# Will this change to a Trainium2 kernel pass its check?

The kernel runs 3 model parts in a row (gptneo, yuan, nllbd) on the 8 cores of one Trainium2 chip. It is written with Tile and Bass and kept as a source tree under src/, which a build step joins into one file. The check builds it, runs it in the instruction-level simulator with the race detector on, and compares the outputs with a reference. The source before the change passes.

## The change

~~~diff
--- a/src/common/bias.py
+++ b/src/common/bias.py
@@ -1,4 +1,5 @@
 def make(k):
+    k.pool.wait_ge(k.sem["qkv_pe"], 3)
     k.pool.tensor_copy(
         k.at["pick"][:, :, :], k.at["ident"][0:8, 0:8].unsqueeze(2).broadcast_to([8, 8, 128])
     ).then_inc(k.sem["pick"], 1)
--- a/src/gptneo/finish.py
+++ b/src/gptneo/finish.py
@@ -10,28 +10,27 @@
     for r in range(8):
         mm = k.pe.matmul(acc, at["perm"][:, :], at["parts"][:, r, :], start=False, stop=r == 7)
     mm.then_inc(sem["sum_pe"], 1)
-    k.act.wait_ge(sem["sum_pe"], 1)
-    k.act.activation(at["y0"][:, :], acc, ACT.Copy).then_inc(sem["sum_act"], 1)
-    k.act.wait_ge(sem["sum_act"], 1)
+    k.dve.wait_ge(sem["sum_pe"], 1)
+    k.dve.tensor_copy(at["y0"][:, :], acc).then_inc(sem["sum_dve"], 1)
+    k.act.wait_ge(sem["sum_dve"], 1)
     k.act.activation(
         at["y0sq"][:, :], at["y0"][:, :], ACT.Square, accum_out=at["msg0"][:, 128:129]
     ).then_inc(sem["sum_act"], 1)
-    k.pe.wait_ge(sem["sum_act"], 1)
+    k.pe.wait_ge(sem["sum_dve"], 1)
     for i in range(2):
         k.pe.transpose(
             k.bank16(5)[:, i * 128 : i * 128 + 128], at["y0"][:, i::2], at["ident"][:, :]
         ).then_inc(sem["sum_pe"], 1)
     k.dve.wait_ge(sem["small"], 16 * SMALL)
     k.dve.tensor_copy(at["g_next32"][:, :], at["g_next"][:, :]).then_inc(sem["sum_dve"], 1)
-    k.dve.wait_ge(sem["sum_dve"], 1)
+    k.dve.wait_ge(sem["sum_dve"], 2)
     k.dve.wait_ge(sem["sum_pe"], 3)
     for i in range(2):
         k.dve.tensor_scalar(
             at["msg0"][:, i * 64 : i * 64 + 64].bitcast(BF16), k.bank16(5)[:, i * 128 : i * 128 + 128],
             at["g_next32"][:, i : i + 1], None, op0=OP.mult,
         ).then_inc(sem["sum_dve"], 1)
-    k.pool.wait_ge(sem["sum_act"], 2)
-    k.pool.wait_ge(sem["sum_dve"], 3)
+    k.pool.wait_ge(sem["sum_act"], 1)
+    k.pool.wait_ge(sem["sum_dve"], 4)
     exchange.gather(k, at["msgs0"][:, :, :], at["msg0"][:, :], "got_y0t")
-    exchange.gather(k, at["y0_all"][:, :, :], at["y0"][:, :], "got_y0")
 
--- a/src/nllbd/load.py
+++ b/src/nllbd/load.py
@@ -17,11 +17,12 @@
     return out + [(k.at[n][:, :, :], tiles(k, n), None) for n in ("w_ck", "w_cv")]
 def loads(k):
     out = [(k.at["w_att"][:, i, :, :], tiles(k, n), ("sc_pe", 2)) for i, n in enumerate(("w_q", "w_k", "w_v", "w_cq"))]
+    quiet = ("got_y1", 16)
     for i, n in enumerate(("w_o", "w_co")):
         src = k.ins[f"nllbd_{n}"][:, :].rearrange("(t p) n -> p t n", p=128)
-        out += [(k.at["w_out"][:, i, t, :], src[:, t, :], None) for t in range(8)]
+        out += [(k.at["w_out"][:, i, t, :], src[:, t, :], quiet) for t in range(8)]
     up = tiles(k, "w_up")
-    out += [(k.at["w_up3"][:, t : t + 2, :], up[:, t : t + 2, :], None) for t in (0, 2, 4, 6)]
+    out += [(k.at["w_up3"][:, t : t + 2, :], up[:, t : t + 2, :], ("got_mix3", 16)) for t in (0, 2, 4, 6)]
     down = k.ins["nllbd_w_down"][:, :].rearrange("(t p) n -> p t n", p=128)
     return out + [(k.at["w_down3"][:, t, :], down[:, t, :], None) for t in range(4)]
 
--- a/src/nllbd/memory.py
+++ b/src/nllbd/memory.py
@@ -8,14 +8,15 @@
         k.pe.wait_ge(sem[f"ring{i % RING}"], LOAD * (i // RING + 1))
     k.pe.wait_ge(sem["small3"], 16 * SMALL)
     k.pe.wait_ge(sem["pick"], 1)
-    k.pe.wait_ge(sem["kt_act"], 16)
-    k.pe.wait_ge(sem["kt_dve"], 16)
+    k.pe.wait_ge(sem["soft_act0"], 2)
+    k.pe.wait_ge(sem["soft_act1"], 2)
+    k.pe.wait_ge(sem["soft_dve0"], 8)
     for a in range(3):
         if a == 2:
             k.pe.wait_ge(sem["mem_act"], 1)
-        pe.transposes(k, 6 + a % 2, [at["mem"][:, a, t::8] for t in range(8)]).then_inc(sem["mem_pe"], 1)
+        pe.transposes(k, a % 2, [at["mem"][:, a, t::8] for t in range(8)]).then_inc(sem["mem_pe"], 1)
         out = at["memt"][:, :, a * 128 : a * 128 + 128]
-        tile = k.bank16(6 + a % 2).rearrange("p (t n) -> p t n", t=8)
+        tile = k.bank16(a % 2).rearrange("p (t n) -> p t n", t=8)
         if a % 2:
             k.dve.wait_ge(sem["mem_pe"], a + 1)
             k.dve.tensor_copy(out, tile).then_inc(sem["mem_dve"], 1)
@@ -25,7 +26,7 @@
     k.pe.wait_ge(sem["mem_act"], 2)
     k.pe.wait_ge(sem["mem_dve"], 1)
     everything = slice(0, 128)
-    keys = k.bank[5][:, 0:384]
+    keys = k.bank[4][:, 0:384]
     pe.chain(k, keys, [(at["w_ck"][:, t, :], at["memt"][:, t, :]) for t in range(8)], stop=False, skip_group_check=True)
     for a in range(3):
         row = bias.along_partitions(k, at["own3"], 4, everything)
@@ -34,12 +35,12 @@
     for a in range(3):
         pairs = [(at["memt"][:, t, a * 128 : a * 128 + 128], at["w_cv"][:, t, :]) for t in range(8)]
         pairs.append(bias.along_columns(k, at["own3"], 5, everything))
-        mm = pe.chain(k, k.bank[7][:, a * 128 : a * 128 + 128], pairs)
+        mm = pe.chain(k, k.bank[5][:, a * 128 : a * 128 + 128], pairs)
     mm.then_inc(sem["mem_pe"], 1)
     k.act.wait_ge(sem["mem_pe"], 4)
     k.act.activation(at["kct"][:, :], keys, ACT.Copy).then_inc(sem["mem_act"], 1)
     k.dve.wait_ge(sem["mem_pe"], 5)
-    k.dve.tensor_copy(at["vc"][:, :], k.bank[7][:, 0:384]).then_inc(sem["mem_dve"], 1)
+    k.dve.tensor_copy(at["vc"][:, :], k.bank[5][:, 0:384]).then_inc(sem["mem_dve"], 1)
     k.dve.wait_ge(sem["small3"], 16 * SMALL)
     k.dve.tensor_copy(at["gb3f"][:, :, :], at["gb3"][:, :, :]).then_inc(sem["mem_dve"], 1)
 
--- a/src/schedule.py
+++ b/src/schedule.py
@@ -17,30 +17,32 @@
 def gptneo_layer(k):
     stream.batch(k, "rows", load.rows(k), k.act)
     stream.batch(k, "small", load.small(k), k.act)
-    stream.batch(k, "cos", yuan_load.small(k), k.act)
-    stream.batch(k, "small3", nllbd_load.small(k), k.act)
     loads = load.loads(k) + yuan_load.projections(k) + yuan_load.keys(k) + nllbd_load.memory(k)
     stream.feed(k, 0, loads + yuan_load.values(k) + nllbd_load.loads(k))
     consts.make(k)
     norm.emit(k)
+    stream.batch(k, "cos", yuan_load.small(k), k.pool)
+    stream.batch(k, "small3", nllbd_load.small(k), k.pool)
     consts.later(k)
     up.emit(k)
     down.emit(k)
-    keys.emit(k, 0, 8)
     finish.emit(k)
 def yuan_layer(k):
-    keys.emit(k, 8, 16)
     project.emit(k)
     rotate.emit(k)
-    keys.emit(k, 16, 32)
-    k.pool.wait_ge(k.sem["qkv_pe"], 3)
     bias.make(k)
     consts.causal(k, nllbd.NEG)
-    scores.emit(k, 0)
-    scores.emit(k, 1)
+    stream.batch(k, "w_o", yuan_load.w_o(k), k.pool)
+    exchange.gather(k, k.at["y0_all"][:, :, :], k.at["y0"][:, :], "got_y0")
+    for n in range(34):
+        if n < 32:
+            keys.emit(k, n)
+        if n >= 2:
+            scores.emit(k, n - 2)
+        if n == 20:
+            soft.emit(k, 0)
+    soft.emit(k, 1)
     memory.emit(k)
-    soft.emit(k, 0)
-    soft.emit(k, 1)
     for h in range(2):
         values.emit(k, h)
     output.emit(k)
--- a/src/yuan/keys.py
+++ b/src/yuan/keys.py
@@ -1,19 +1,18 @@
 from src.common import pe
 from src.common.names import ACT, LOAD, RING
-from src.yuan import config, load
-def emit(k, first, last):
-    at, sem = k.at, k.sem
-    for n in range(first, last):
-        i = config.KEY_LOADS + n
-        k.pe.wait_ge(sem[f"ring{i % RING}"], LOAD * (i // RING + 1))
-        k.pe.wait_ge(sem["kt_dve" if n % 2 else "kt_act"], n // 2)
-        tiles = [at["kv"][:, n, r * 128 : r * 128 + 128] for r in range(8)]
-        pe.transposes(k, 6 + n % 2, tiles).then_inc(sem["kt_pe"], 1)
-        if n % 2:
-            k.dve.wait_ge(sem["kt_pe"], n + 1)
-            k.dve.tensor_copy(at["kt"][:, n, :], k.bank16(7)).then_inc(sem["kt_dve"], 1)
-        else:
-            k.act.wait_ge(sem["kt_pe"], n + 1)
-            k.act.activation(at["kt"][:, n, :], k.bank16(6), ACT.Copy).then_inc(sem["kt_act"], 1)
-            load.w_o(k, n // 2)
+from src.yuan import config
+def emit(k, n):
+    at, sem, i = k.at, k.sem, config.KEY_LOADS + n
+    k.pe.wait_ge(sem[f"ring{i % RING}"], LOAD * (i // RING + 1))
+    k.pe.wait_ge(sem["kt_dve" if n % 2 else "kt_act"], n // 2)
+    tiles = [at["kv"][:, n, r * 128 : r * 128 + 128] for r in range(8)]
+    pe.transposes(k, 6 + n % 2, tiles).then_inc(sem["kt_pe"], 1)
+    out = at["kt"][:, n, :].rearrange("p (f r c) -> p f r c", f=8, r=8)
+    tile = k.bank16(6 + n % 2).rearrange("p (r c f) -> p f r c", f=8, r=8)
+    if n % 2:
+        k.dve.wait_ge(sem["kt_pe"], n + 1)
+        k.dve.tensor_copy(out, tile).then_inc(sem["kt_dve"], 1)
+    else:
+        k.act.wait_ge(sem["kt_pe"], n + 1)
+        k.act.activation(out, tile, ACT.Copy).then_inc(sem["kt_act"], 1)
 
--- a/src/yuan/load.py
+++ b/src/yuan/load.py
@@ -19,6 +19,7 @@
         (k.at["cos"][:, 64:128], k.ins["yuan_cos"][0:1, :].partition_broadcast(128)),
         (k.at["sin"][:, :], k.ins["yuan_sin"][0:1, :].partition_broadcast(128)),
     ]
-def w_o(k, t):
-    k.act.dma_start(k.at["w_o"][:, t, :], k.ins["yuan_w_o"][t * 128 : t * 128 + 128, :]).then_inc(k.sem["w_o"], 16)
+def w_o(k):
+    src = k.ins["yuan_w_o"][:, :].rearrange("(t p) n -> p t n", p=128)
+    return [(k.at["w_o"][:, t : t + 4, :], src[:, t : t + 4, :]) for t in (0, 4, 8, 12)]
 
--- a/src/yuan/output.py
+++ b/src/yuan/output.py
@@ -4,9 +4,9 @@
     at, sem = k.at, k.sem
     k.pool.wait_ge(sem["mix_act"], 2)
     exchange.gather(k, at["mixes"][:, :, :], at["mixt"][:, :], "got_mix")
-    k.pe.wait_ge(sem["w_o"], 16 * 16)
+    k.pe.wait_ge(sem["w_o"], 16 * 4)
     k.pe.wait_ge(sem["qkv_act"], 1)
-    acc = k.bank[4][:, 0:256]
+    acc = k.bank[0][:, 0:256]
     k.pe.matmul(acc, at["unperm"][:, :], at["y0"][:, :], start=True, stop=False)
     k.pe.wait_ge(sem["got_mix"], exchange.ALL)
     for t in range(16):
--- a/src/yuan/scores.py
+++ b/src/yuan/scores.py
@@ -1,16 +1,17 @@
 from src.yuan import rotate
-def emit(k, h):
-    at, sem = k.at, k.sem
-    k.pe.wait_ge(sem["rot_dve"], rotate.SPREAD)
-    k.pe.wait_ge(sem["kt_act"], 8 * h + 8)
-    k.pe.wait_ge(sem["kt_dve"], 8 * h + 8)
-    for m in range(32):
-        block = at["kt"][:, 16 * h + m // 2, :].rearrange("p (r c) -> p r c", r=8)
+def emit(k, n):
+    at, sem, h, g = k.at, k.sem, n // 16, n % 16
+    if n == 0:
+        k.pe.wait_ge(sem["rot_dve"], rotate.SPREAD)
+    k.pe.wait_ge(sem["kt_dve" if n % 2 else "kt_act"], n // 2 + 1)
+    for m in (2 * g, 2 * g + 1):
         for j in range(4):
+            f = 2 * j + m % 2
             mm = k.pe.matmul(
-                k.bank[h][32 * j : 32 * j + 32, 0:128].rearrange("p (r c) -> p r c", r=8),
-                at["spread"][:, 4 * h + j, m * 32 : m * 32 + 32], block[:, :, 2 * j + m % 2 :: 8],
+                k.bank[h][32 * j : 32 * j + 32, 0:128],
+                at["spread"][:, 4 * h + j, m * 32 : m * 32 + 32], at["kt"][:, n, f * 128 : f * 128 + 128],
                 start=m == 0, stop=m == 31, tile_position=(0, 32 * j),
             )
-    mm.then_inc(sem["sc_pe"], 1)
+    if g == 15:
+        mm.then_inc(sem["sc_pe"], 1)
 
~~~

## Review

The diff moves memory and output onto other PSUM banks: keys to bank 4, values to bank 5, transposes to banks 0 and 1, the output sum to bank 0. Which files name a PSUM bank, with which numbers, across src/?

~~~text
$ grep -rnE 'bank(16)?[\[(]|bank(16)? =|def bank|pe\.transposes\(' src
src/gptneo/down.py:13:                k.bank[n][:, :], at["hidt"][:, j, :], at["w_down"][:, j, n * 512 : n * 512 + 512],
src/gptneo/down.py:22:            k.act.activation(out, k.bank[n][:, :], ACT.Copy).then_inc(sem["down_act"], 1)
src/gptneo/down.py:25:            k.dve.tensor_copy(out, k.bank[n][:, :]).then_inc(sem["down_dve"], 1)
src/gptneo/norm.py:13:    k.pe.transpose(k.bank16(4)[:, 0:32], at["gb_rows"][:, :], at["ident"][0:32, 0:32]).then_inc(sem["n1_pe"], 1)
src/gptneo/norm.py:15:    k.dve.tensor_copy(at["gb"][:, :], k.bank16(4)[:, 0:32]).then_inc(sem["n1_dve"], 1)
src/gptneo/norm.py:20:            k.bank16(t // 4)[:, t % 4 * 128 : t % 4 * 128 + 128], at["h"][:, t * 128 : t * 128 + 128], at["ident"][:, :]
src/gptneo/norm.py:30:            out, tile = at["ht"][:, t, :], k.bank16(q)[:, t % 4 * 128 : t % 4 * 128 + 128]
src/gptneo/up.py:15:                k.bank[4 + j // 4][:, j % 4 * 128 : j % 4 * 128 + 128],
src/gptneo/up.py:22:            k.bank[4 + j // 4][:, j % 4 * 128 : j % 4 * 128 + 128],
src/gptneo/up.py:31:            at["hidt"][:, 4 * half : 4 * half + 4, :], k.bank[4 + half][:, :].rearrange("p (j n) -> p j n", j=4),
src/gptneo/finish.py:6:    acc = k.bank[4][:, 0:256]
src/gptneo/finish.py:22:            k.bank16(5)[:, i * 128 : i * 128 + 128], at["y0"][:, i::2], at["ident"][:, :]
src/gptneo/finish.py:30:            at["msg0"][:, i * 64 : i * 64 + 64].bitcast(BF16), k.bank16(5)[:, i * 128 : i * 128 + 128],
src/nllbd/norm.py:13:        pe.transposes(k, 6 + half, tiles).then_inc(sem["ln_pe"], 1)
src/nllbd/norm.py:19:        out, tile = at["ht3"][:, t, :], k.bank16(6 + t // 4)[:, t % 4 * 128 : t % 4 * 128 + 128]
src/nllbd/mlp.py:12:                k.bank[0][:, j * 128 : j * 128 + 128], at["w_up3"][:, t, j * 128 : j * 128 + 128], at["ht3"][:, t, :],
src/nllbd/mlp.py:17:            k, k.bank[0][:, j * 128 : j * 128 + 128], [bias.along_partitions(k, at["up3"], j, slice(0, 128))],
src/nllbd/mlp.py:22:    k.act.activation(at["hidt3"][:, :], k.bank[0][:, :], ACT.Relu).then_inc(sem["mlp_act"], 1)
src/nllbd/mlp.py:28:        pe.chain(k, k.bank[2 + n][:, :], pairs).then_inc(sem["mlp_pe"], 1)
src/nllbd/mlp.py:31:    k.act.activation(part[:, 0:512], k.bank[2][:, :], ACT.Copy).then_inc(sem["mlp_act"], 1)
src/nllbd/mlp.py:33:    k.dve.tensor_copy(part[:, 512:1024], k.bank[3][:, :]).then_inc(sem["mlp_dve"], 1)
src/nllbd/project.py:7:    out = k.bank[0][:, place * 128 : place * 128 + 128]
src/nllbd/project.py:20:    pe.chain(k, k.bank[1][:, 0:128], pairs).then_inc(sem["proj_pe"], 1)
src/nllbd/project.py:22:    k.act.activation(at["qkt"][:, :], k.bank[0][:, 0:256], ACT.Copy).then_inc(sem["proj_act"], 1)
src/nllbd/project.py:24:    k.dve.tensor_copy(at["v3"][:, :], k.bank[1][:, 0:128]).then_inc(sem["proj_dve"], 1)
src/nllbd/project.py:28:    k.act.activation(k.at["qct"][:, :], k.bank[0][:, 0:128], ACT.Copy).then_inc(k.sem["proj_act"], 1)
src/nllbd/merge.py:10:        pe.chain(k, k.bank[4 + n][:, :], pairs, stop=False)
src/nllbd/merge.py:17:            mm = pe.chain(k, k.bank[4 + n][:, :], [pair], start=False, stop=t == 7)
src/nllbd/merge.py:24:            k.act.activation(out[:, cols], k.bank[4][:, :], ACT.Copy).then_inc(sem["merge"], 1)
src/nllbd/merge.py:27:            k.dve.tensor_copy(out[:, cols], k.bank[5][:, :]).then_inc(sem["merge"], 1)
src/nllbd/merge.py:30:            k.dve.tensor_tensor(out[:, cols], k.bank[4 + n][:, :], x[:, cols], OP.add).then_inc(sem["merge"], 1)
src/nllbd/memory.py:16:        pe.transposes(k, 6 + a % 2, [at["mem"][:, a, t::8] for t in range(8)]).then_inc(sem["mem_pe"], 1)
src/nllbd/memory.py:18:        tile = k.bank16(6 + a % 2).rearrange("p (t n) -> p t n", t=8)
src/nllbd/memory.py:28:    keys = k.bank[5][:, 0:384]
src/nllbd/memory.py:37:        mm = pe.chain(k, k.bank[7][:, a * 128 : a * 128 + 128], pairs)
src/nllbd/memory.py:42:    k.dve.tensor_copy(at["vc"][:, :], k.bank[7][:, 0:384]).then_inc(sem["mem_dve"], 1)
src/nllbd/finish.py:11:    acc = k.bank[1][:, 0:128]
src/nllbd/attend.py:10:        mm = pe.chain(k, k.bank[2 + h][:, 0:keys], [(qt[rows, :], kt[rows, :])], stop=u == 1, tile_position=(64 * h, 0))
src/nllbd/attend.py:12:            mm = pe.chain(k, k.bank[2 + h][:, 0:keys], [(at["ident"][:, :], at["causal"][:, :])], start=False)
src/nllbd/attend.py:17:        scores = k.bank[2 + h][:, 0:keys]
(68 lines in all)
~~~

The grep printed 40 of 68 lines, so the bank list is incomplete, with yuan's lines likely among the missing ones. The schedule hunk reorders keys, scores, soft and memory and adds loads on k.pool. In what order does src/schedule.py emit soft, memory.emit and the stages after them?

~~~text
$ cat -n src/schedule.py | sed -n '1,75p'
1	from src.common import bias, consts, exchange, stream
2	from src.gptneo import down, finish, load, norm, up
3	from src.nllbd import attend, memory, merge, mlp, project as nllbd_project
4	from src.nllbd import config as nllbd
5	from src.nllbd import finish as nllbd_finish
6	from src.nllbd import load as nllbd_load
7	from src.nllbd import norm as nllbd_norm
8	from src.yuan import keys, output, project, rotate, scores, soft, values
9	from src.yuan import load as yuan_load
10	def store(k):
11	    flat = [k.at[f"y{i}_all"][:, :, :].rearrange("p a c -> p (a c)") for i in range(3)]
12	    rows = k.outs[0][:, :].rearrange("(g j i) c -> j g i c", j=4, i=2)
13	    for j in range(4):
14	        k.act.dma_start(rows[j, :, :, :], flat[0][32 * j : 32 * j + 32, :])
15	    k.sp.dma_start(k.outs[2][:, :], flat[2])
16	    k.sp.dma_start(k.outs[1][:, :], flat[1])
17	def gptneo_layer(k):
18	    stream.batch(k, "rows", load.rows(k), k.act)
19	    stream.batch(k, "small", load.small(k), k.act)
20	    stream.batch(k, "cos", yuan_load.small(k), k.act)
21	    stream.batch(k, "small3", nllbd_load.small(k), k.act)
22	    loads = load.loads(k) + yuan_load.projections(k) + yuan_load.keys(k) + nllbd_load.memory(k)
23	    stream.feed(k, 0, loads + yuan_load.values(k) + nllbd_load.loads(k))
24	    consts.make(k)
25	    norm.emit(k)
26	    consts.later(k)
27	    up.emit(k)
28	    down.emit(k)
29	    keys.emit(k, 0, 8)
30	    finish.emit(k)
31	def yuan_layer(k):
32	    keys.emit(k, 8, 16)
33	    project.emit(k)
34	    rotate.emit(k)
35	    keys.emit(k, 16, 32)
36	    k.pool.wait_ge(k.sem["qkv_pe"], 3)
37	    bias.make(k)
38	    consts.causal(k, nllbd.NEG)
39	    scores.emit(k, 0)
40	    scores.emit(k, 1)
41	    memory.emit(k)
42	    soft.emit(k, 0)
43	    soft.emit(k, 1)
44	    for h in range(2):
45	        values.emit(k, h)
46	    output.emit(k)
47	def nllbd_layer(k):
48	    at, sem = k.at, k.sem
49	    x = at["y1_all"][:, 0:4, :].rearrange("p a c -> p (a c)")
50	    k.dve.wait_ge(sem["got_y1"], exchange.ALL)
51	    k.pe.wait_ge(sem["got_y1"], exchange.ALL)
52	    k.pe.wait_ge(sem["causal"], 2)
53	    nllbd_norm.emit(k, 0, x)
54	    nllbd_project.own(k)
55	    k.pe.wait_ge(sem["proj_act"], 1)
56	    k.pe.wait_ge(sem["proj_dve"], 1)
57	    attend.emit(k, 0, at["qkt"][:, 0:128], at["qkt"][:, 128:256], [at["v3"]], at["mixt3"][:, :], at["mixes3"][:, :, :], "got_mix3")
58	    merge.emit(k, 0, at["mixes3"], "got_mix3", x, at["x2"])
59	    nllbd_norm.emit(k, 1, at["x2"])
60	    nllbd_project.cross(k)
61	    k.pe.wait_ge(sem["proj_act"], 2)
62	    vc = [at["vc"][:, j * 128 : j * 128 + 128] for j in range(3)]
63	    attend.emit(k, 1, at["qct"][:, :], at["kct"][:, :], vc, at["mixtc"][:, :], at["mixesc"][:, :, :], "got_mixc")
64	    merge.emit(k, 1, at["mixesc"], "got_mixc", at["x2"], at["x3"])
65	    nllbd_finish.own_columns(k)
66	    nllbd_norm.emit(k, 2, at["x3"])
67	    mlp.up(k)
68	    mlp.down(k)
69	    nllbd_finish.emit(k)
70	def run(k):
71	    with k.tc.tile_critical(name="layers"):
72	        gptneo_layer(k)
73	        yuan_layer(k)
74	        nllbd_layer(k)
75	        k.pool.wait_ge(k.sem["sent"], 9 * exchange.SENT)
~~~

The bank grep left the yuan and common lines unprinted. The hunks of memory.py and output.py put work in banks 0, 1, 4 and 5, and scores.py writes bank[h]. Which lines in src/yuan name a bank, wait on a semaphore, or increment one, so that both sides of each bank handover can be seen?

~~~text
$ grep -rnE 'bank|wait_ge|then_inc|gather' src/yuan
src/yuan/soft.py:8:    scores = k.bank[h][:, 0:128]
src/yuan/soft.py:9:    k.dve.wait_ge(sem["sc_pe"], h + 1)
src/yuan/soft.py:10:    k.dve.wait_ge(sem["rot_dve"], rotate.SCORE)
src/yuan/soft.py:11:    k.dve.reduce_max(shift, scores, axis=k.x_axis).then_inc(d, 1)
src/yuan/soft.py:12:    k.dve.wait_ge(d, 1)
src/yuan/soft.py:13:    k.dve.tensor_scalar(shift, shift, new, -scale, op0=OP.max, op1=OP.mult).then_inc(d, 1)
src/yuan/soft.py:14:    k.act.wait_ge(d, 2)
src/yuan/soft.py:16:    k.act.activation(at["p_new"][:, h : h + 1], new, ACT.Exp, bias=shift, scale=scale).then_inc(a, 1)
src/yuan/soft.py:17:    k.dve.wait_ge(a, 2)
src/yuan/soft.py:20:    ).then_inc(d, 1)
src/yuan/soft.py:21:    k.dve.wait_ge(d, 3)
src/yuan/soft.py:22:    k.dve.reciprocal(tot, tot).then_inc(d, 1)
src/yuan/soft.py:23:    k.dve.wait_ge(d, 4)
src/yuan/soft.py:24:    k.dve.tensor_scalar(at[f"inv{h}"][:, :], at["ident"][:, :], tot, None, op0=OP.mult).then_inc(d, 1)
src/yuan/soft.py:28:    ).then_inc(d, 1)
src/yuan/soft.py:29:    k.pe.wait_ge(d, 5)
src/yuan/soft.py:32:            k.bank[4 + 2 * h + r // 4][:, r % 4 * 128 : r % 4 * 128 + 128],
src/yuan/soft.py:36:            mm.then_inc(sem["pt_pe"], 1)
src/yuan/soft.py:37:    k.dve.wait_ge(sem["mask"], 2)
src/yuan/soft.py:39:        k.dve.wait_ge(sem["pt_pe"], 2 * h + half + 1)
src/yuan/soft.py:41:            at[f"pd{h}"][:, 4 * half : 4 * half + 4, :], k.bank[4 + 2 * h + half][:, :].rearrange("p (r c) -> p r c", r=4),
src/yuan/soft.py:43:        ).then_inc(d, 1)
src/yuan/output.py:5:    k.pool.wait_ge(sem["mix_act"], 2)
src/yuan/output.py:6:    exchange.gather(k, at["mixes"][:, :, :], at["mixt"][:, :], "got_mix")
src/yuan/output.py:7:    k.pe.wait_ge(sem["w_o"], 16 * 16)
src/yuan/output.py:8:    k.pe.wait_ge(sem["qkv_act"], 1)
src/yuan/output.py:9:    acc = k.bank[4][:, 0:256]
src/yuan/output.py:11:    k.pe.wait_ge(sem["got_mix"], exchange.ALL)
src/yuan/output.py:16:    mm.then_inc(sem["o_pe"], 1)
src/yuan/output.py:17:    k.act.wait_ge(sem["o_pe"], 1)
src/yuan/output.py:18:    k.act.activation(at["y1"][:, :], acc, ACT.Copy).then_inc(sem["o_act"], 1)
src/yuan/output.py:19:    k.pool.wait_ge(sem["o_act"], 1)
src/yuan/output.py:20:    exchange.gather(k, at["y1_all"][:, :, :], at["y1"][:, :], "got_y1")
src/yuan/values.py:5:    bank = k.bank[2 + h]
src/yuan/values.py:6:    k.pe.wait_ge(sem["qkv_act"], 1)
src/yuan/values.py:7:    k.pe.wait_ge(sem[f"soft_dve{h}"], 6)
src/yuan/values.py:9:        bank[:, 0:128], at["v16"][:, h * 128 : h * 128 + 128], at[f"diag{h}"][:, :], start=True, stop=False,
src/yuan/values.py:12:    k.pe.wait_ge(sem[f"soft_dve{h}"], 8)
src/yuan/values.py:15:        k.pe.wait_ge(sem[f"ring{i % RING}"], LOAD * (i // RING + 1))
src/yuan/values.py:19:                bank[:, 8 * g : 8 * g + 8].rearrange("p (j i) -> p j i", i=2),
(94 lines in all)
~~~

The schedule listing, from before the change, has memory ahead of both soft calls; the diff puts it after them and before values; soft.py line 32 writes banks 4+2h onward and values.py line 5 takes bank 2+h; yuan/project and rotate stayed unprinted. The hazards to weigh are bank reuse by memory and output, the got_y1 count of 16, and feed order. How do the src/common functions feed and batch wait and increment?

~~~text
$ grep -rnE . src/common/stream.py
1:from src.common.names import LOAD, RING
2:AHEAD = 6
3:def feed(k, first, loads):
4:    for i, (dst, src, gate) in enumerate(loads, first):
5:        if gate:
6:            k.sp.wait_ge(k.sem[gate[0]], gate[1])
7:        if i >= AHEAD:
8:            k.sp.wait_ge(k.sem[f"ring{(i - AHEAD) % RING}"], LOAD * ((i - AHEAD) // RING + 1))
9:        k.sp.dma_start(dst, src).then_inc(k.sem[f"ring{i % RING}"], LOAD)
10:def batch(k, sem, loads, engine):
11:    for dst, src in loads:
12:        engine.dma_start(dst, src).then_inc(k.sem[sem], 16)
~~~

The nllbd/load.py hunk adds waits for got_y1 and got_mix3 at 16, while output.py line 11 waits for exchange.ALL. What are the counts ALL and SENT in src/common/exchange.py, and who increments the got semaphores?

~~~text
$ grep -rnE . src/common/exchange.py
1:ALL = 16
2:SENT = 16
3:def gather(k, out, src, sem):
4:    k.pool.remote_dma_broadcast_einops(out, src, k.sem[sem], k.sem["sent"], repeat="R p c -> S p R c")
5:def scatter(k, out, src, sem):
6:    k.pool.remote_dma_broadcast_einops(out, src, k.sem[sem], k.sem["sent"], rearrange="R p S c -> S p R c")
~~~

Exchange.py lines 1 to 4 set ALL to 16 for a whole gather, so a wait for 16 on got_y1 is the complete count. Stream.py lines 4 to 9 feed through k.sp with gates in order. Which lines name w_out, w_up3, y0_all, w_o and own3, and who waits for got_y0 and sent?

~~~text
$ grep -rnE '"(w_out|w_up3|y0_all|w_o|got_y0|sent|own3|memt|kct|vc|w_ck|mem|pick|kt|kv|msgs0|y0sq|spread|causal)"' src
src/gptneo/finish.py:17:        at["y0sq"][:, :], at["y0"][:, :], ACT.Square, accum_out=at["msg0"][:, 128:129]
src/gptneo/finish.py:35:    exchange.gather(k, at["msgs0"][:, :, :], at["msg0"][:, :], "got_y0t")
src/gptneo/finish.py:36:    exchange.gather(k, at["y0_all"][:, :, :], at["y0"][:, :], "got_y0")
src/nllbd/config.py:16:    **{f"nllbd_{n}": (None, EIGHT) for n in ("w_q", "w_k", "w_v", "w_cq", "w_ck", "w_cv", "w_up")},
src/nllbd/mlp.py:12:                k.bank[0][:, j * 128 : j * 128 + 128], at["w_up3"][:, t, j * 128 : j * 128 + 128], at["ht3"][:, t, :],
src/nllbd/project.py:11:    return pe.chain(k, out, [bias.along_partitions(k, at["own3"], row, ALL)], start=False)
src/nllbd/project.py:19:    pairs.append(bias.along_columns(k, at["own3"], 2, ALL))
src/nllbd/merge.py:16:            pair = (mixes[:, t, :], at["w_out"][:, u, t, 512 * n : 512 * n + 512])
src/nllbd/memory.py:10:    k.pe.wait_ge(sem["pick"], 1)
src/nllbd/memory.py:16:        pe.transposes(k, 6 + a % 2, [at["mem"][:, a, t::8] for t in range(8)]).then_inc(sem["mem_pe"], 1)
src/nllbd/memory.py:17:        out = at["memt"][:, :, a * 128 : a * 128 + 128]
src/nllbd/memory.py:29:    pe.chain(k, keys, [(at["w_ck"][:, t, :], at["memt"][:, t, :]) for t in range(8)], stop=False, skip_group_check=True)
src/nllbd/memory.py:31:        row = bias.along_partitions(k, at["own3"], 4, everything)
src/nllbd/memory.py:35:        pairs = [(at["memt"][:, t, a * 128 : a * 128 + 128], at["w_cv"][:, t, :]) for t in range(8)]
src/nllbd/memory.py:36:        pairs.append(bias.along_columns(k, at["own3"], 5, everything))
src/nllbd/memory.py:40:    k.act.activation(at["kct"][:, :], keys, ACT.Copy).then_inc(sem["mem_act"], 1)
src/nllbd/memory.py:42:    k.dve.tensor_copy(at["vc"][:, :], k.bank[7][:, 0:384]).then_inc(sem["mem_dve"], 1)
src/nllbd/finish.py:8:    k.act.dma_start(k.at["x3_own"][:, :], k.at["x3"][:, bass.ds(pid * config.COLS, config.COLS)]).then_inc(k.sem["own3"], 16)
src/nllbd/finish.py:12:    pe.chain(k, acc, [bias.along_columns(k, at["own3"], 6, slice(0, 128))], stop=False)
src/nllbd/finish.py:16:    k.dve.wait_ge(sem["own3"], 16)
src/nllbd/attend.py:12:            mm = pe.chain(k, k.bank[2 + h][:, 0:keys], [(at["ident"][:, :], at["causal"][:, :])], start=False)
src/nllbd/load.py:8:    out += [(k.at["own3"][i : i + 1, :], vec(n).unsqueeze(0)) for i, n in enumerate(config.OWN)]
src/nllbd/load.py:16:    out = [(k.at["mem"][:, a, :], mem[:, a, :], ("qkv_pe", 3)) for a in range(3)]
src/nllbd/load.py:17:    return out + [(k.at[n][:, :, :], tiles(k, n), None) for n in ("w_ck", "w_cv")]
src/nllbd/load.py:20:    for i, n in enumerate(("w_o", "w_co")):
src/nllbd/load.py:22:        out += [(k.at["w_out"][:, i, t, :], src[:, t, :], None) for t in range(8)]
src/nllbd/load.py:24:    out += [(k.at["w_up3"][:, t : t + 2, :], up[:, t : t + 2, :], None) for t in (0, 2, 4, 6)]
src/schedule.py:52:    k.pe.wait_ge(sem["causal"], 2)
src/schedule.py:62:    vc = [at["vc"][:, j * 128 : j * 128 + 128] for j in range(3)]
src/schedule.py:63:    attend.emit(k, 1, at["qct"][:, :], at["kct"][:, :], vc, at["mixtc"][:, :], at["mixesc"][:, :, :], "got_mixc")
src/schedule.py:75:        k.pool.wait_ge(k.sem["sent"], 9 * exchange.SENT)
src/schedule.py:76:        k.sp.wait_ge(k.sem["got_y0"], exchange.ALL)
src/schedule.py:79:        for name in ("y0_all", "y1_all", "y2_all"):
src/common/bias.py:3:        k.at["pick"][:, :, :], k.at["ident"][0:8, 0:8].unsqueeze(2).broadcast_to([8, 8, 128])
src/common/bias.py:4:    ).then_inc(k.sem["pick"], 1)
src/common/bias.py:7:    return k.at["pick"][0:n, i, :], rows[:, cols]
src/common/bias.py:10:    return rows[:, cols], k.at["pick"][0:n, i, :]
src/common/arena.py:15:    (A, 65536, (("kv", [128, 32, 1024], BF16),)),
src/common/arena.py:16:    (B, 65536, (("kt", [128, 32, 1024], BF16),)),
src/common/arena.py:19:        ("mem", [128, 3, 1024], BF16), ("memt", [128, 8, 384], BF16), ("w_ck", [128, 8, 128], BF16),
(77 lines in all)
~~~

The diff loads w_o, w_out and w_up3 and gathers y0_all at other times, so their bytes matter. Does src/main.py or another file outside the stages set the addresses, the semaphores and the PSUM banks?

~~~text
$ grep -rnE 'sbuf|psum|PSUM|alloc|semaphore|\.tile\(|tile_pool|release|overlay|offset|place' src
src/main.py:11:    with tc.nc.sbuf_tensor("slab", [128, (arena.END - arena.BASE) // 4], F32):
src/nllbd/project.py:5:def transposed(k, u, w, row, place):
src/nllbd/project.py:7:    out = k.bank[0][:, place * 128 : place * 128 + 128]
src/common/kit.py:9:        self.sem = {n: tc.alloc_semaphore(n, fresh=True) for n in names.SEMAPHORES}
src/common/kit.py:10:        self.bank = [tc.nc.alloc_psum_tensor(f"bank{i}", [128, 512], names.F32) for i in range(8)]
src/common/kit.py:11:        self.at = {n: arena.place(tc.nc, n, *spot) for n, spot in arena.spots().items()}
src/common/arena.py:69:def place(nc, name, offset, shape, dtype):
src/common/arena.py:70:    return nc.alloc_sbuf_tensor_at(name, shape, dtype, offset=offset)
src/build.py:3:The modules import each other as usual, by full path: "from src.common.arena import place", "from src.common import arena".
src/build.py:20:    return SRC.parent / (module.replace(".", "/") + ".py")
src/build.py:47:        self.prefix = "" if name == "src.main" else name.removeprefix("src.").replace(".", "_") + "__"
src/build.py:89:            self.edits.append((n.lineno, n.col_offset, n.end_col_offset, new))
src/build.py:95:                self.edit(n.lineno, n.col_offset, n.id, new)
src/build.py:103:                        self.edits.append((a.lineno, a.col_offset, a.end_col_offset, f"{a.name} as {self.prefix}{short}"))
src/build.py:105:                        self.edits.append((a.lineno, a.col_offset, a.end_col_offset, f"{a.name}, {short} as {self.prefix}{short}"))
src/build.py:108:            self.edits.append((n.lineno, n.col_offset, n.end_col_offset, "global " + ", ".join(self.prefix + x for x in n.names)))
src/build.py:112:            self.edit(n.lineno, line.index(n.name.encode(), line.index(b"class " if isinstance(n, ast.ClassDef) else b"def ", n.col_offset) + 4), n.name, self.prefix + n.name)
src/build.py:181:    def place(name):
src/build.py:186:                place(x)
src/build.py:191:            place(name)
src/build.py:195:        where.append((len(out), name.replace(".", "/") + ".py"))
~~~

Arena.py lines 15 and 16 place kv and kt in regions A and B, and kit.py line 10 fixes eight PSUM banks; schedule.py line 76 waits got_y0 on k.sp. Which tiles of the diff (w_o, y0, y0_all, cos, own3, w_out, w_up3, mem, p tiles) share bytes with kt, kv or others?

~~~text
$ cat -n src/common/arena.py | sed -n '1,72p'
1	from math import prod
2	from src.common.names import BF16, F32
3	BASE, END = 16512, 229344
4	A = BASE
5	B = A + 65536
6	D = B + 65536
7	E = D + 24576
8	LANES = (
9	    (A, 65536, (("w_up", [128, 16, 1024], BF16), ("w_down", [128, 8, 2048], BF16))),
10	    (B + 40960, 24576, (
11	        ("x", [128, 2048], BF16), ("h", [128, 2048], BF16), ("ht", [128, 16, 128], BF16),
12	        ("hidt", [128, 8, 128], BF16), ("part", [128, 8, 256], BF16), ("parts", [128, 8, 256], BF16),
13	        ("b_up", [1, 1024], BF16),
14	    )),
15	    (A, 65536, (("kv", [128, 32, 1024], BF16),)),
16	    (B, 65536, (("kt", [128, 32, 1024], BF16),)),
17	    (D, 24576, (("w_qkv", [128, 3, 8, 512], BF16),)),
18	    (D, 24576, (
19	        ("mem", [128, 3, 1024], BF16), ("memt", [128, 8, 384], BF16), ("w_ck", [128, 8, 128], BF16),
20	        ("w_cv", [128, 8, 128], BF16), ("kct", [128, 384], BF16), ("vc", [128, 384], BF16), ("gb3f", [128, 6, 8], F32),
21	        ("pick", [8, 8, 128], BF16), ("causal", [128, 128], BF16),
22	    )),
23	    (B, 65536, (
24	        ("w_att", [128, 4, 8, 128], BF16), ("w_out", [128, 2, 8, 1024], BF16), ("w_up3", [128, 8, 512], BF16),
25	        ("w_down3", [128, 4, 1024], BF16),
26	    )),
27	    (A, 65536, (
28	        ("h3", [128, 1024], BF16), ("ht3", [128, 8, 128], BF16), ("stats3", [128, 2, 6], F32), ("mv3", [128, 2], F32),
29	        ("rstd3", [128, 1], F32), ("qkt", [128, 256], BF16), ("qct", [128, 128], BF16), ("v3", [128, 128], BF16),
30	        ("p3", [128, 2, 384], F32), ("pn3", [128, 2, 384], BF16), ("pt3", [128, 2, 384], BF16), ("shift3", [128, 2], F32),
31	        ("tot3", [128, 2], F32), ("mixt3", [128, 128], BF16), ("mixtc", [128, 128], BF16), ("x2", [128, 1024], F32),
32	        ("x3", [128, 1024], F32), ("hidt3", [128, 512], BF16), ("part3", [128, 8, 128], BF16), ("x3_own", [128, 128], F32),
33	        ("y2", [128, 128], BF16),
34	    )),
35	    (E, 8192, (*((f"turn{i}", [128, 256], F32) for i in (1, 2, 3, 4)),)),
36	    (E, 8192, (
37	        ("p0", [128, 128, 8], BF16), ("p1", [128, 128, 8], BF16), ("pd0", [128, 8, 128], BF16), ("pd1", [128, 8, 128], BF16),
38	    )),
39	    (E, 8192, (("y1_all", [128, 8, 256], BF16),)),
40	    (E + 8192, 16384, (("spread", [128, 8, 1024], BF16),)),
41	    (E + 8192, 16384, (
42	        ("mixes3", [128, 8, 128], BF16), ("mixesc", [128, 8, 128], BF16), ("parts3", [128, 8, 128], BF16),
43	        ("y2_all", [128, 8, 128], BF16),
44	    )),
45	    (E + 24576, END - E - 24576, (
46	        ("ident", [128, 128], BF16), ("perm", [128, 128], BF16), ("unperm", [128, 128], BF16), ("ones", [1, 128], BF16), ("mhalf", [128, 1], F32),
47	        ("gb_rows", [32, 128], BF16), ("gb", [128, 32], F32), ("b_down", [1, 256], BF16),
48	        ("g_next", [128, 2], BF16), ("g_next32", [128, 2], F32), ("stats", [128, 4, 6], F32), ("mv", [128, 2], F32),
49	        ("rstd", [128, 1], F32), ("x_own", [128, 256], BF16), ("y0", [128, 256], BF16), ("y0sq", [128, 256], BF16),
50	        ("msg0", [128, 129], F32), ("msgs0", [128, 8, 129], F32), ("y0_all", [128, 8, 256], BF16),
51	        ("w_o", [128, 16, 256], BF16), ("cos", [128, 128], BF16), ("sin", [128, 64], BF16),
52	        ("ms", [128, 1], F32), ("rs", [128, 1], F32), ("q16", [128, 256], BF16), ("v16", [128, 256], BF16),
53	        ("s_new", [128, 2], F32), ("p_new", [128, 2], F32), ("shift", [128, 2], F32), ("sum", [128, 2], F32), ("tot", [128, 2], F32),
54	        ("of8", [128, 8], F32), ("mask", [128, 128], F32), ("inv0", [128, 128], BF16), ("inv1", [128, 128], BF16),
55	        ("diag0", [128, 128], BF16), ("diag1", [128, 128], BF16),
56	        ("mixt", [128, 256], BF16), ("mixes", [128, 8, 256], BF16), ("y1", [128, 256], BF16),
57	        ("gb3", [128, 6, 8], BF16), ("own3", [7, 128], BF16), ("wide3", [2, 1024], BF16), ("up3", [4, 128], BF16),
58	    )),
59	)
60	def spots():
61	    out = {}
62	    for base, room, tensors in LANES:
63	        at = base
64	        for name, shape, dtype in tensors:
65	            out[name] = (at, shape, dtype)
66	            at += -(-prod(shape[1:]) * (4 if dtype == F32 else 2) // 32) * 32
67	        assert at <= base + room, (tensors[0][0], at - base, room)
68	    return out
69	def place(nc, name, offset, shape, dtype):
70	    return nc.alloc_sbuf_tensor_at(name, shape, dtype, offset=offset)
~~~

Arena.py lines 45 to 58 give y0, y0_all, w_o, cos and own3 separate bytes; line 23 lays w_att, w_out and w_up3 over kt. keys.emit 0 now follows project and rotate, so a project wait on a count from keys would block. Which counts and banks decide that, over src/?

~~~text
$ grep -rnE 'sum_act|sum_dve|got_y0|"kt_|kt_pe|"mask"|ones\("mask|"sc_pe"|soft_dve|soft_act|^SMALL|SMALL =|SPREAD =|SCORE =|"pick"\]|bank.*(acc|qkv)|sem\["w_o"\]' src
src/gptneo/finish.py:14:    k.act.activation(at["y0"][:, :], acc, ACT.Copy).then_inc(sem["sum_act"], 1)
src/gptneo/finish.py:15:    k.act.wait_ge(sem["sum_act"], 1)
src/gptneo/finish.py:18:    ).then_inc(sem["sum_act"], 1)
src/gptneo/finish.py:19:    k.pe.wait_ge(sem["sum_act"], 1)
src/gptneo/finish.py:25:    k.dve.tensor_copy(at["g_next32"][:, :], at["g_next"][:, :]).then_inc(sem["sum_dve"], 1)
src/gptneo/finish.py:26:    k.dve.wait_ge(sem["sum_dve"], 1)
src/gptneo/finish.py:32:        ).then_inc(sem["sum_dve"], 1)
src/gptneo/finish.py:33:    k.pool.wait_ge(sem["sum_act"], 2)
src/gptneo/finish.py:34:    k.pool.wait_ge(sem["sum_dve"], 3)
src/gptneo/finish.py:35:    exchange.gather(k, at["msgs0"][:, :, :], at["msg0"][:, :], "got_y0t")
src/gptneo/finish.py:36:    exchange.gather(k, at["y0_all"][:, :, :], at["y0"][:, :], "got_y0")
src/gptneo/load.py:3:SMALL = 4
src/nllbd/memory.py:10:    k.pe.wait_ge(sem["pick"], 1)
src/nllbd/memory.py:11:    k.pe.wait_ge(sem["kt_act"], 16)
src/nllbd/memory.py:12:    k.pe.wait_ge(sem["kt_dve"], 16)
src/nllbd/load.py:11:SMALL = 16
src/nllbd/load.py:19:    out = [(k.at["w_att"][:, i, :, :], tiles(k, n), ("sc_pe", 2)) for i, n in enumerate(("w_q", "w_k", "w_v", "w_cq"))]
src/schedule.py:76:        k.sp.wait_ge(k.sem["got_y0"], exchange.ALL)
src/common/bias.py:3:        k.at["pick"][:, :, :], k.at["ident"][0:8, 0:8].unsqueeze(2).broadcast_to([8, 8, 128])
src/common/bias.py:4:    ).then_inc(k.sem["pick"], 1)
src/common/bias.py:7:    return k.at["pick"][0:n, i, :], rows[:, cols]
src/common/bias.py:10:    return rows[:, cols], k.at["pick"][0:n, i, :]
src/common/arena.py:54:        ("of8", [128, 8], F32), ("mask", [128, 128], F32), ("inv0", [128, 128], BF16), ("inv1", [128, 128], BF16),
src/common/names.py:7:    "boot", "mask", "rows", "small", "cos", "sent",
src/common/names.py:9:    "sum_pe", "sum_act", "sum_dve",
src/common/names.py:10:    "got_parts", "got_y0t", "got_y0",
src/common/names.py:11:    "kt_pe", "kt_act", "kt_dve", "rms", "qkv_pe", "qkv_act", "rot_dve", "qt_pe", "spread",
src/common/names.py:12:    "sc_pe", "pt_pe", "soft_dve0", "soft_act0", "soft_dve1", "soft_act1", "pv_pe", "mix_act", "w_o", "o_pe", "o_act",
src/common/consts.py:17:    at, mask = k.at, k.sem["mask"]
src/common/consts.py:25:    k.dve.tensor_copy(at["mask"][:, :].rearrange("p (j g i) -> p j g i", j=4, i=2), of8).then_inc(mask, 1)
src/yuan/soft.py:5:    at, sem, d, a = k.at, k.sem, k.sem[f"soft_dve{h}"], k.sem[f"soft_act{h}"]
src/yuan/soft.py:9:    k.dve.wait_ge(sem["sc_pe"], h + 1)
src/yuan/soft.py:37:    k.dve.wait_ge(sem["mask"], 2)
src/yuan/soft.py:42:            at["mask"][:, :].unsqueeze(1).broadcast_to([128, 4, 128]), OP.mult,
src/yuan/output.py:7:    k.pe.wait_ge(sem["w_o"], 16 * 16)
src/yuan/values.py:7:    k.pe.wait_ge(sem[f"soft_dve{h}"], 6)
src/yuan/values.py:12:    k.pe.wait_ge(sem[f"soft_dve{h}"], 8)
src/yuan/project.py:6:    k.dve.wait_ge(sem["got_y0t"], exchange.ALL)
src/yuan/project.py:14:    k.pe.wait_ge(sem["got_y0t"], exchange.ALL)
src/yuan/project.py:27:    k.act.activation(at["v16"][:, :], k.bank[5][:, 0:256], ACT.Copy, scale=at["rs"][:, :]).then_inc(sem["qkv_act"], 1)
(52 lines in all)
~~~

The printed lines show project.py waiting for got_y0t, with no kt wait of project.py among the 40 printed of 52, and its line 27 reading bank 5 by ACT for v16. The banks of project and rotate, the V load gates and the soft lines reading scores remain open. Which src/yuan lines name them, and where does k.pool stand?

~~~text
$ grep -rnE 'bank(16)?[\[(]|scores[,)]|"(kt_pe|qt_pe|spread|rot_dve|qkv_pe|qkv_act|kt_act|kt_dve)"|k\.pool|SPREAD =|SPREAD,' src/yuan
src/yuan/soft.py:8:    scores = k.bank[h][:, 0:128]
src/yuan/soft.py:10:    k.dve.wait_ge(sem["rot_dve"], rotate.SCORE)
src/yuan/soft.py:11:    k.dve.reduce_max(shift, scores, axis=k.x_axis).then_inc(d, 1)
src/yuan/soft.py:32:            k.bank[4 + 2 * h + r // 4][:, r % 4 * 128 : r % 4 * 128 + 128],
src/yuan/soft.py:41:            at[f"pd{h}"][:, 4 * half : 4 * half + 4, :], k.bank[4 + 2 * h + half][:, :].rearrange("p (r c) -> p r c", r=4),
src/yuan/output.py:5:    k.pool.wait_ge(sem["mix_act"], 2)
src/yuan/output.py:8:    k.pe.wait_ge(sem["qkv_act"], 1)
src/yuan/output.py:9:    acc = k.bank[4][:, 0:256]
src/yuan/output.py:19:    k.pool.wait_ge(sem["o_act"], 1)
src/yuan/values.py:5:    bank = k.bank[2 + h]
src/yuan/values.py:6:    k.pe.wait_ge(sem["qkv_act"], 1)
src/yuan/values.py:9:        bank[:, 0:128], at["v16"][:, h * 128 : h * 128 + 128], at[f"diag{h}"][:, :], start=True, stop=False,
src/yuan/values.py:19:                bank[:, 8 * g : 8 * g + 8].rearrange("p (j i) -> p j i", i=2),
src/yuan/values.py:25:    k.act.activation(at["mixt"][:, h * 128 : h * 128 + 128], bank[:, 0:128], ACT.Copy).then_inc(sem["mix_act"], 1)
src/yuan/project.py:12:    k.pool.wait_ge(sem["rms"], 2)
src/yuan/project.py:13:    k.pool.tensor_tensor(at["rs"][:, :], at["ms"][:, :], at["mhalf"][:, :], OP.pow).then_inc(sem["rms"], 1)
src/yuan/project.py:22:            mm = k.pe.matmul(k.bank[3 + c][:, 0:256], xt, w, start=t == 0, stop=t == 15)
src/yuan/project.py:24:                mm.then_inc(sem["qkv_pe"], 1)
src/yuan/project.py:26:    k.act.wait_ge(sem["qkv_pe"], 3)
src/yuan/project.py:27:    k.act.activation(at["v16"][:, :], k.bank[5][:, 0:256], ACT.Copy, scale=at["rs"][:, :]).then_inc(sem["qkv_act"], 1)
src/yuan/scores.py:4:    k.pe.wait_ge(sem["rot_dve"], rotate.SPREAD)
src/yuan/scores.py:5:    k.pe.wait_ge(sem["kt_act"], 8 * h + 8)
src/yuan/scores.py:6:    k.pe.wait_ge(sem["kt_dve"], 8 * h + 8)
src/yuan/scores.py:11:                k.bank[h][32 * j : 32 * j + 32, 0:128].rearrange("p (r c) -> p r c", r=8),
src/yuan/scores.py:12:                at["spread"][:, 4 * h + j, m * 32 : m * 32 + 32], block[:, :, 2 * j + m % 2 :: 8],
src/yuan/rotate.py:2:SPREAD, SCORE = 9, 13
src/yuan/rotate.py:4:    at, d = k.at, k.sem["rot_dve"]
src/yuan/rotate.py:5:    x = bank[:, 0:256].rearrange("p (h t e) -> p h t e", h=2, t=2)
src/yuan/rotate.py:9:    k.dve.scalar_tensor_tensor(t1, bank[:, 0:256].rearrange("p (h e) -> p h e", h=2), rs, cos, OP.mult, OP.mult).then_inc(d, 1)
src/yuan/rotate.py:13:    d = k.sem["rot_dve"]
src/yuan/rotate.py:17:    at, sem, d = k.at, k.sem, k.sem["rot_dve"]
src/yuan/rotate.py:21:    k.dve.wait_ge(sem["qkv_pe"], 1)
src/yuan/rotate.py:22:    products(k, k.bank[3], at["turn1"][:, :].rearrange("p (h e) -> p h e", h=2), split("turn2"))
src/yuan/rotate.py:28:            k.bank16(2)[:, h * 128 : h * 128 + 128], at["q16"][:, h * 128 : h * 128 + 128], at["ident"][:, :]
src/yuan/rotate.py:29:        ).then_inc(sem["qt_pe"], 1)
src/yuan/rotate.py:30:    k.dve.wait_ge(sem["qkv_pe"], 2)
src/yuan/rotate.py:31:    products(k, k.bank[4], at["turn3"][:, :].rearrange("p (h e) -> p h e", h=2), split("turn4"))
src/yuan/rotate.py:32:    k.dve.wait_ge(sem["qt_pe"], 2)
src/yuan/rotate.py:33:    k.dve.wait_ge(sem["spread"], 1)
src/yuan/rotate.py:34:    k.dve.tensor_copy(at["spread"][:, :, 0::33], k.bank16(2)[:, 0:256].rearrange("p (w m) -> p w m", m=32)).then_inc(d, 1)
(47 lines in all)
~~~

The lines show project on banks 3, 4 and 5 and rotate on banks 2, 3 and 4; k.pool stands there for rms, mix_act and o_act. The V load gates did not appear. Memory now waits for soft_act0 2, soft_act1 2 and soft_dve0 8 before writing banks 0, 1, 4 and 5. Do soft.py's increments 1 to 8 cover its reads of those banks?

~~~text
$ cat -n src/yuan/soft.py | sed -n '1,45p'
1	from src.common import softmax
2	from src.common.names import ACT, OP
3	from src.yuan import config, rotate
4	def emit(k, h):
5	    at, sem, d, a = k.at, k.sem, k.sem[f"soft_dve{h}"], k.sem[f"soft_act{h}"]
6	    new, shift, tot = at["s_new"][:, h : h + 1], at["shift"][:, h : h + 1], at["tot"][:, h : h + 1]
7	    p8, scale = at[f"p{h}"], config.SCALE
8	    scores = k.bank[h][:, 0:128]
9	    k.dve.wait_ge(sem["sc_pe"], h + 1)
10	    k.dve.wait_ge(sem["rot_dve"], rotate.SCORE)
11	    k.dve.reduce_max(shift, scores, axis=k.x_axis).then_inc(d, 1)
12	    k.dve.wait_ge(d, 1)
13	    k.dve.tensor_scalar(shift, shift, new, -scale, op0=OP.max, op1=OP.mult).then_inc(d, 1)
14	    k.act.wait_ge(d, 2)
15	    softmax.exp(k, p8[:, :, :], scores.unsqueeze(2).broadcast_to([128, 128, 8]), shift, scale, at["sum"][:, h : h + 1], a)
16	    k.act.activation(at["p_new"][:, h : h + 1], new, ACT.Exp, bias=shift, scale=scale).then_inc(a, 1)
17	    k.dve.wait_ge(a, 2)
18	    k.dve.tensor_scalar(
19	        tot, at["sum"][:, h : h + 1], 0.125, at["p_new"][:, h : h + 1], op0=OP.mult, op1=OP.add
20	    ).then_inc(d, 1)
21	    k.dve.wait_ge(d, 3)
22	    k.dve.reciprocal(tot, tot).then_inc(d, 1)
23	    k.dve.wait_ge(d, 4)
24	    k.dve.tensor_scalar(at[f"inv{h}"][:, :], at["ident"][:, :], tot, None, op0=OP.mult).then_inc(d, 1)
25	    k.dve.tensor_scalar(
26	        at[f"diag{h}"][:, :], at["unperm"][:, :], at["p_new"][:, h : h + 1], tot,
27	        op0=OP.mult, op1=OP.mult,
28	    ).then_inc(d, 1)
29	    k.pe.wait_ge(d, 5)
30	    for r in range(8):
31	        mm = k.pe.matmul(
32	            k.bank[4 + 2 * h + r // 4][:, r % 4 * 128 : r % 4 * 128 + 128],
33	            p8[:, r * 16 : r * 16 + 16, :].rearrange("p a b -> p (a b)"), at[f"inv{h}"][:, :],
34	        )
35	        if r % 4 == 3:
36	            mm.then_inc(sem["pt_pe"], 1)
37	    k.dve.wait_ge(sem["mask"], 2)
38	    for half in range(2):
39	        k.dve.wait_ge(sem["pt_pe"], 2 * h + half + 1)
40	        k.dve.tensor_tensor(
41	            at[f"pd{h}"][:, 4 * half : 4 * half + 4, :], k.bank[4 + 2 * h + half][:, :].rearrange("p (r c) -> p r c", r=4),
42	            at["mask"][:, :].unsqueeze(1).broadcast_to([128, 4, 128]), OP.mult,
43	        ).then_inc(d, 1)
~~~

Soft.py line 15 is the ACT read of bank h and line 11 the DVE read, both before soft_act 2; line 43 brings soft_dve to 8 after the reads of banks 4 and 5. With the diff every keys.emit stands behind rotate, while k.sp feeds in order. Which gates do the key and V loads in src/yuan/load.py carry?

~~~text
$ cat -n src/yuan/load.py | sed -n '1,26p'
1	def block(past, n):
2	    head = past[:, n // 16, :, :].rearrange("(g f) (p r) e -> g p f (r e)", f=8, r=8)
3	    return head[n % 16, :, :, :]
4	def projections(k):
5	    out = []
6	    for c, n in enumerate("qkv"):
7	        src = k.ins[f"yuan_w_{n}"][:, :].rearrange("(r p i) n -> p r (i n)", p=128, i=2)
8	        out += [(k.at["w_qkv"][:, c, r : r + 2, :], src[:, r : r + 2, :], None) for r in (0, 2, 4, 6)]
9	    return out
10	def keys(k):
11	    past = k.ins["yuan_k_past"][:, :, :, :]
12	    return [(k.at["kv"][:, n, :], block(past, n), ("up_pe", 2) if n < 16 else ("down_pe", 4)) for n in range(32)]
13	def values(k):
14	    past = k.ins["yuan_v_past"][:, :, :, :]
15	    return [(k.at["kv"][:, n, :], block(past, n), ("kt_pe", n + 1)) for n in range(32)]
16	def small(k):
17	    return [
18	        (k.at["cos"][:, 0:64], k.ins["yuan_cos"][0:1, :].partition_broadcast(128)),
19	        (k.at["cos"][:, 64:128], k.ins["yuan_cos"][0:1, :].partition_broadcast(128)),
20	        (k.at["sin"][:, :], k.ins["yuan_sin"][0:1, :].partition_broadcast(128)),
21	    ]
22	def w_o(k, t):
23	    k.act.dma_start(k.at["w_o"][:, t, :], k.ins["yuan_w_o"][t * 128 : t * 128 + 128, :]).then_inc(k.sem["w_o"], 16)
~~~

Load.py line 15 gates V load n at kt_pe n+1, after the transposes that read kv tile n; line 12 gates keys at up_pe and down_pe, both emitted before keys. Some wait lines of finish, rotate and norm stayed unread. Does the check find any hazard in the changed kernel?

## Verdict

1. The change interleaves key transposes with scores, moves memory behind both soft calls onto banks 0, 1, 4 and 5, moves the output sum to bank 0, and shifts loads and the y0_all gather.
2. Memory waited for kt_act and kt_dve 16 on banks 6 and 7. It now waits for soft_act0 and soft_act1 2, after soft.py lines 11 and 15 read banks 0 and 1, and soft_dve0 8, which line 43 raises after the DVE instruction of lines 40 to 43 has read banks 4 and 5 (named on line 41).
3. The output sum follows memory's PE wait for mem_act 2, so both ACT copies of bank 0 are finished.
4. Soft 1 takes banks 6 and 7 after scores 30 and 31 waited for kt_act 16 and kt_dve 16.
5. w_att keeps sc_pe 2; w_out and w_up3 follow it on k.sp. got_y1 16 and got_mix3 16 equal ALL, the whole gather. w_out serves merge, after got_y1; w_up3 serves mlp, after got_mix3. No cycle appears.
6. V loads wait for kt_pe n+1; memory's loads ahead of them wait for qkv_pe 3, and project precedes keys.
7. The kt layout (f r c) at f = 2j + m % 2 picks the old strided columns.
8. In finish, sum_dve 1 is y0, 2 is g_next32, 3 and 4 are msg0; the waits match.
9. The heaviest risk is bank reuse by memory and output, which steps 2 and 3 close. Still open: bank 2 between down's copies and rotate line 28, whose waits were not read; rms and got_y0t likely order it.

Forecast: passes.

## The check

~~~text
tile_stack_gptneo_yuan_nllbd.py: 36 modules, 1001 lines
Relative error of output 0 in the simulator: 2.730e-03
Relative error of output 1 in the simulator: 4.034e-03
Relative error of output 2 in the simulator: 6.542e-03
1 passed
~~~

## What the pass rests on

The check passed with relative errors up to 6.542e-03, so no hazard fired, though the pass shows no cause. In scores.py PE now waits for the copy count of the kt tile it is about to read, two tiles behind keys.emit. Does the check fail once that wait is gone?

The wait for kt_act or kt_dve at n // 2 + 1 in scores.py orders PE's reads of kt tile n behind the ACT or DVE copy that writes it. For tiles up to 29 the keys.emit of tile n + 2 puts the same count on PE first. For tiles 30 and 31 no later keys.emit exists, so this wait alone, on the lines read, holds PE back. Without it the copies of tiles 30 and 31 and the score matmuls have no order, which should be a data race.

~~~diff
--- a/src/yuan/scores.py
+++ b/src/yuan/scores.py
@@ -3,7 +3,6 @@
     at, sem, h, g = k.at, k.sem, n // 16, n % 16
     if n == 0:
         k.pe.wait_ge(sem["rot_dve"], rotate.SPREAD)
-    k.pe.wait_ge(sem["kt_dve" if n % 2 else "kt_act"], n // 2 + 1)
     for m in (2 * g, 2 * g + 1):
         for j in range(4):
             f = 2 * j + m % 2
~~~

The check should fail with the race detector naming kt, tile 30 or 31, between a PE score matmul and an ACT or DVE copy; a read of bytes still belonging to parts is the likely alternative.

~~~text
tile_stack_gptneo_yuan_nllbd.py: 36 modules, 1000 lines
E   concourse.bass_interp.WorkerRaceCondition: Worker process crashed during simulation: 1 (exit code 1), 2 (exit code 1), 3 (exit code 1), 4 (exit code 1), 5 (exit code 1), 6 (exit code 1), 7 (exit code 1), 8 (exit code 1)
E   Worker 1 raised bass_rust.RaceCondition: Single-core race (core 0)
E   READ(timed_kernel/kt_104) without proper synchronization with prior op WRITE(timed_kernel/kt_104) which is Activation instruction #38, but this READ is only synchronized with Activation instructions through #37.
E   Prior Instruction I-1678 : ACT Activation wait:S[kt_pe]>=31 out=[dt.bfloat16@timed_kernel/kt_104_set+30720:[[32768, 128], [1, 1024]]] in=[dt.bfloat16@bank6_set:[[1024, 128], [1, 8], [8, 128]], 0, 1, 0] func=ActivationFunctionType.Copy  update:S[kt_act]++1 layer=timed_kernel
E   Current Instruction I-1707 :  PE Matmult out=[dt.float32@bank1_set:[[512, 32], [1, 128]]] in=[dt.bfloat16@timed_kernel/kt_104_set+30720:[[32768, 128], [1, 128]], dt.bfloat16@timed_kernel/spread_149_set+4992:[[8192, 128], [1, 32]]] start_tensor_calc=False stop_tensor_calc=False tile_size=(128, 32) tile_position=(0, 0)  layer=timed_kernel
E   Prior WRITE AP: PhysicalAccessPattern(ap=[[32768, 128], [1, 1024]], offset=30720, dtype=dt.bfloat16, dynamic_ap_info=None, memref='timed_kernel/kt_104', memsetref='timed_kernel/kt_104_set', shape_register=None, bass_ap=None)
E   Current READ AP: PhysicalAccessPattern(ap=[[32768, 128], [1, 128]], offset=30720, dtype=dt.bfloat16, dynamic_ap_info=None, memref='timed_kernel/kt_104', memsetref='timed_kernel/kt_104_set', shape_register=None, bass_ap=None)
E   Shadow view of prior WRITE:1188
E   Shadow view of current READ:1208
E   Prior Instruction Traceback:
E     File "test_sim_stack_gptneo_yuan_nllbd.py", line 1161, in test_tile_stack_gptneo_yuan_nllbd
E       _rtest()
E     File "test_sim_stack_gptneo_yuan_nllbd.py", line 867, in test_tile_stack_gptneo_yuan_nllbd
E       _ret = tile_stack_gptneo_yuan_nllbd_kernel(tc, ins, outs)
E     File "src/main.py:13, in tile_stack_gptneo_yuan_nllbd_kernel
E       schedule__run(k)
E     File "src/schedule.py:75, in schedule__run
E       schedule__yuan_layer(k)
E     File "src/schedule.py:39, in schedule__yuan_layer
E       yuan_keys__emit(k, n)
E     File "src/yuan/keys.py:17, in yuan_keys__emit
E       k.act.activation(out, tile, common_names__ACT.Copy).then_inc(sem["kt_act"], 1)
E   Current Instruction Traceback:
E     File "test_sim_stack_gptneo_yuan_nllbd.py", line 1161, in test_tile_stack_gptneo_yuan_nllbd
E       _rtest()
E     File "test_sim_stack_gptneo_yuan_nllbd.py", line 867, in test_tile_stack_gptneo_yuan_nllbd
E       _ret = tile_stack_gptneo_yuan_nllbd_kernel(tc, ins, outs)
E     File "src/main.py:13, in tile_stack_gptneo_yuan_nllbd_kernel
E       schedule__run(k)
E     File "src/schedule.py:75, in schedule__run
E       schedule__yuan_layer(k)
E     File "src/schedule.py:41, in schedule__yuan_layer
E       yuan_scores__emit(k, n - 2)
E     File "src/yuan/scores.py:9, in yuan_scores__emit
E       mm = k.pe.matmul(
E   caused by RuntimeError: in instruction I-1707: OpDebugInfo(OpDebugInfoData { op_name: None, tensorizer_id: None, filename: Some("tile_stack_gptneo_yuan_nllbd.py"), lineno: Some(801), bass_funcname: Some("yuan_scores__emit"), kernel_name: Some("test_tile_stack_gptneo_yuan_nllbd:timed_kernel"), 
E   (The other workers' errors are in this exception's `raised`, and on stderr.)
1 failed
~~~

## Why

In the passing version, src/yuan/scores.py makes PE wait for kt_act (even n) or kt_dve (odd n) at n // 2 + 1 before it reads kt tile n. In src/yuan/keys.py ACT or DVE writes that tile and raises the count. With the wait in scores.py removed, the run failed with RaceCondition: a PE matmul read kt at offset 30720, which is tile 30 at 1024 columns a tile, unordered with ACT's copy. Tiles up to 29 still have the same wait in keys.emit of tile n + 2, which PE reaches first. The runs do not isolate the new PSUM banks, the later y0_all gather or the got_y1 and got_mix3 gates.

In these runs, score reads of kt held where PE waited for the copies' counts first, and failed at tile 30 without that wait.

Read before the verdict: src/schedule.py:1-75, src/common/arena.py:1-72, src/yuan/soft.py:1-45, src/yuan/load.py:1-26.
